# Will this change to a Trainium2 kernel pass its check?

The kernel runs 3 model parts in a row (bertb, ebf, cerebras) on the 8 cores of one Trainium2 chip. It is written with Tile and Bass and kept as a source tree under src/, which a build step joins into one file. The check builds it, runs it in the instruction-level simulator with the race detector on, and compares the outputs with a reference. The source before the change passes.

## The change

~~~diff
--- a/src/bertb/ffn.py
+++ b/src/bertb/ffn.py
@@ -1,5 +1,5 @@
 from src.bertb.config import LOC, WIDE
-from src.bertb.plan import ATT, B_DOWN, B_O
+from src.bertb.plan import ATT, B_DOWN, B_O, PE_VEC
 from src.common import stream
 from src.common.mm import accumulate, pair
 from src.common.types import ACT
@@ -11,10 +11,13 @@
         return [pair(k.arena, bank, 128)[:, b] for b in range(2)]
     return [k.arena.bank(bank, 64, 384, row0=64 * b) for b in range(2)]
 def pads(k, n):
-    k.nc.gpsimd.memset(k.t["rows1"][:], 0.0).then_inc(k.s.pool, 1)
+    k.nc.gpsimd.wait_ge(k.s.pe, PE_VEC)
     for name in ("recv", "x1T", "hidT"):
         k.nc.gpsimd.memset(k.t[name][:, :, LOC:], 0.0).then_inc(k.s.pool, 1)
-    return n._replace(pool=n.pool + 4)
+    return n._replace(pool=n.pool + 3)
+def zero_rows(k, n):
+    k.nc.gpsimd.memset(k.t["rows1"][:], 0.0).then_inc(k.s.pool, 1)
+    return n._replace(pool=n.pool + 1)
 def residual(k):
     nc, s, t = k.nc, k.s, k.t
     nc.tensor.wait_ge(s.first["own"], 64)
@@ -26,12 +29,12 @@
             part = slice(384 * b, 384 * b + 384)
             accumulate(nc, ps, [(t["ident"][0:rows, 0:m], t["own"][0:rows, i, part])], stop=False)
             accumulate(nc, ps, [(t["ones"][:, 0:m], t["rows0"][:, B_O + 384 * b : B_O + 384 * b + 384])], start=False, stop=False)
-def project(k, n):
+def project(k, n, pool):
     nc, s, t = k.nc, k.s, k.t
     wo = [k.u[f"bertb_wo{h}"] for h in range(2)]
     for w in wo:
         stream.arrived(nc.tensor, s, w)
-    nc.tensor.wait_ge(s.pool, n.pool)
+    nc.tensor.wait_ge(s.pool, pool)
     for i in ORDER:
         nc.tensor.wait_ge(s.rx["mix0b" if i == 0 else "mix0a"], 16)
         for r in range(8):
--- a/src/common/consts.py
+++ b/src/common/consts.py
@@ -18,7 +18,7 @@
         ],
     )
 def load_id(nc, s, t):
-    nc.gpsimd.dma_start(out=t["pid"][:], in_=bass.AP(nc.partition_id_tensor, 0, [[0, 128], [1, 1]])).then_inc(s.first["pid"], 16)
+    nc.sync.dma_start(out=t["pid"][:], in_=bass.AP(nc.partition_id_tensor, 0, [[0, 128], [1, 1]])).then_inc(s.first["pid"], 16)
 def emit(nc, s, n, t):
     nc.vector.memset(t["rows0"][:], 0.0).then_inc(s.dve, 1)
     nc.vector.memset(t["vec_rows"][:], 0.0).then_inc(s.dve, 1)
--- a/src/schedule.py
+++ b/src/schedule.py
@@ -40,9 +40,9 @@
             cerebras(k, n, pid)
         store(tc, outs, dram, t)
 def first_loads(k):
+    consts.load_id(k.nc, k.s, k.t)
     load.first_sync(k)
     load.first_act(k)
-    consts.load_id(k.nc, k.s, k.t)
 def bertb(k, pid):
     nc, s, t = k.nc, k.s, k.t
     n = consts.emit(nc, s, Counts(), t)
@@ -56,14 +56,16 @@
     n = project.frames(k, n)
     n = project.emit(k, n)
     n = attend.emit(k, n)
+    n = ffn.pads(k, n)
     n = attend.send_segs(k, n)
     n = attend.send_rest(k, n)
-    n = ffn.pads(k, n)
+    padded = n.pool
+    n = ffn.zero_rows(k, n)
     load.late_sync(k)
     ebf_load.rows(k, n.pool)
     ffn.residual(k)
     n = vec.transpose(nc, s, n, k.arena, t["vec_rows"], t["ident"], t["vec"], 4)
-    n = ffn.project(k, n)
+    n = ffn.project(k, n, padded)
     stream.load(nc, s, [u for u in k.u.values() if bertb_plan.PE_OUT < u.after <= ebf_plan.PE_ATTEND])
     n = norms.norm_a(k, n)
     n = taps.gate(k, n)
~~~

## Review

The diff makes pads wait on s.pe reaching PE_VEC and moves it ahead of attend.send_segs, while rows1 is zeroed later in zero_rows. Where is PE_VEC defined, and which lines touch rows1, x1T, hidT, recv and pid across src/?

~~~text
$ grep -rnE 'PE_VEC|"rows1"|"x1T"|"hidT"|"recv"|"pid"|s\.pool\b|n\.pool|pool=' src
src/ebf/norm_in.py:9:    norm.stats(nc, s, n.dve, n.pool, halves(x), t["stat"], LOC, 16, EPS, t["par"], shift=False)
src/ebf/norm_in.py:10:    norm.apply(nc, s, n.dve + 3, n.pool + 2, t["xhat"][:], x, t["stat"], LOC, 16)
src/ebf/norm_in.py:21:    return n._replace(dve=n.dve + 10, pool=n.pool + 2, act=n.act + 6, pe=n.pe + 2)
src/ebf/hand.py:13:    norm.stats(nc, s, n.dve, n.pool, halves(x), t["stat"], m, 0, EPS, t["par"], shift=False)
src/ebf/hand.py:14:    norm.apply(nc, s, n.dve + 3, n.pool + 2, t["xhat3"][:], x, t["stat"], m, 0)
src/ebf/hand.py:15:    return n._replace(dve=n.dve + 4, pool=n.pool + 2)
src/ebf/mlp.py:11:    norm.stats(nc, s, n.dve, n.pool, x, t["stat"], OWN, 0, EPS, t["par"], shift=False)
src/ebf/mlp.py:12:    norm.apply(nc, s, n.dve + 3, n.pool + 2, halves(t["xhat2"][:]), x, t["stat"], OWN, 0)
src/ebf/mlp.py:15:    return n._replace(dve=n.dve + 4, pool=n.pool + 2, act=n.act + 1)
src/ebf/mlp.py:48:        accumulate(nc, ps, [(t["ones"][:, 0:128], t["rows1"][:, B_DOWN + 384 * b : B_DOWN + 384 * b + 384])], start=False, stop=False)
src/ebf/project.py:33:    nc.tensor.wait_ge(s.pool, n.pool)
src/ebf/project.py:37:        accumulate(nc, ps, [(t["ones"][:, 0:128], t["rows1"][:, B_V + 384 * b : B_V + 384 * b + 384])], stop=False)
src/ebf/merge.py:49:        accumulate(nc, ps, [(t["ones"][:, 0:128], t["rows1"][:, B_MERGE + 384 * b : B_MERGE + 384 * b + 384])], start=False, stop=False)
src/ebf/merge.py:62:    nc.tensor.wait_ge(s.pool, n.pool)
src/ebf/gate.py:29:    return n._replace(pe=n.pe + 26, act=n.act + 24, dve=n.dve + 5, pool=n.pool + 1)
src/ebf/gate.py:53:    nc.gpsimd.tensor_tensor(t["var_g"][:, 1:2], t["var_g"][:, 0:1], t["par"][0:LOC, 4:5], ALU.pow).then_inc(s.pool, 1)
src/ebf/gate.py:54:    nc.vector.wait_ge(s.pool, n.pool + 1)
src/ebf/plan.py:28:            ("rows1", [128, 2304], BF16, 0),
src/ebf/taps.py:6:    k.nc.gpsimd.wait_ge(k.s.pool, n.pool)
src/ebf/taps.py:8:    k.nc.gpsimd.tensor_scalar(b_q, b_q, 0.125, None, ALU.mult).then_inc(k.s.pool, 1)
src/ebf/taps.py:10:    return n._replace(pool=n.pool + 13)
src/ebf/taps.py:13:    k.nc.gpsimd.tensor_scalar(mid, mid, 1.0, None, ALU.add).then_inc(k.s.pool, 1)
src/ebf/taps.py:14:    k.nc.gpsimd.wait_ge(k.s.pool, n.pool + 1)
src/ebf/taps.py:16:    return n._replace(pool=n.pool + 13)
src/ebf/taps.py:18:    k.nc.gpsimd.memset(k.t["ones_f"][:], 1.0).then_inc(k.s.pool, 1)
src/ebf/taps.py:20:        k.nc.gpsimd.memset(k.t[name][..., first:], 0.0).then_inc(k.s.pool, 1)
src/ebf/taps.py:21:    k.nc.gpsimd.wait_ge(k.s.pool, n.pool + 4)
src/ebf/taps.py:22:    k.nc.gpsimd.tensor_copy(k.t["sel"][:, 0:OWN].rearrange("p (g q) -> p g q", g=3), own(k.t["ident"][0:LOC, 0:LOC])).then_inc(k.s.pool, 1)
src/ebf/taps.py:23:    return n._replace(pool=n.pool + 5)
src/ebf/taps.py:25:    k.nc.gpsimd.wait_ge(k.s.pool, n.pool)
src/ebf/taps.py:26:    k.nc.gpsimd.memset(k.t["prob"][96:128], 0.0).then_inc(k.s.pool, 1)
src/ebf/taps.py:27:    k.nc.gpsimd.wait_ge(k.s.pool, n.pool + 1)
src/ebf/taps.py:28:    return n._replace(pool=n.pool + 1)
src/ebf/taps.py:32:        k.nc.gpsimd.memset(k.t[name][:, :, OWN:], 0.0).then_inc(k.s.pool, 1)
src/ebf/taps.py:33:    return n._replace(pool=n.pool + 2)
src/ebf/taps.py:39:        k.nc.gpsimd.tensor_tensor(t[out][:, c], eye, tap.unsqueeze(2).broadcast_to(shape), ALU.mult).then_inc(k.s.pool, 1)
src/ebf/attend.py:70:    k.nc.scalar.wait_ge(k.s.pool, n.pool)
src/ebf/load.py:10:    nc.sync.wait_ge(s.pool, pool)
src/ebf/load.py:12:        nc.sync.dma_start(out=k.t["rows1"][0:1, col : col + 768], in_=bass.AP(k.ins[name], 0, [[768, 1], [1, 768]])).then_inc(s.first["row1"], 16)
src/schedule.py:63:    ebf_load.rows(k, n.pool)
(116 lines in all)
~~~

The result was cut at 40 of 116 lines: it placed rows1 in src/ebf/plan.py line 28 but did not show PE_VEC's definition or the bertb lines. Which lines under src/bertb set PE_VEC and use s.pool, x1T, hidT and recv?

~~~text
$ grep -rnE 'PE_VEC|"x1T"|"hidT"|"recv"|s\.pool\b|gpsimd|PE_[A-Z]+ *=' src/bertb
src/bertb/output.py:4:    k.nc.gpsimd.wait_ge(k.s.dve, n.dve)
src/bertb/project.py:10:    nc.gpsimd.wait_ge(s.pool, n.pool)
src/bertb/project.py:12:        nc.gpsimd.memset(t[name][64:128, :], 0.0).then_inc(s.pool, 1)
src/bertb/project.py:13:    nc.gpsimd.wait_ge(s.pool, n.pool + 4)
src/bertb/project.py:15:        nc.gpsimd.memset(t["vab"][:, :, head, HEAD:], 1.0).then_inc(s.pool, 1)
src/bertb/project.py:16:    nc.gpsimd.wait_ge(s.pool, n.pool + 6)
src/bertb/project.py:18:        nc.gpsimd.memset(t[name][64:65, :], 1.0).then_inc(s.pool, 1)
src/bertb/project.py:74:    k.nc.tensor.wait_ge(k.s.pool, 4)
src/bertb/plan.py:18:        ("recv", [128, 8, WIDE], BF16, 59200),
src/bertb/plan.py:37:        ("x1T", [128, 6, WIDE], BF16, 18432),
src/bertb/plan.py:38:        ("hidT", [128, 24, WIDE], BF16, 20736),
src/bertb/plan.py:44:PE_PROJECT, PE_ATTEND, PE_VEC, PE_OUT, PE_NORM, PE_UP, PE_DOWN, PE_END = 0, 16, 19, 22, 24, 28, 52, 57
src/bertb/ffn.py:14:    k.nc.gpsimd.memset(k.t["rows1"][:], 0.0).then_inc(k.s.pool, 1)
src/bertb/ffn.py:15:    for name in ("recv", "x1T", "hidT"):
src/bertb/ffn.py:16:        k.nc.gpsimd.memset(k.t[name][:, :, LOC:], 0.0).then_inc(k.s.pool, 1)
src/bertb/ffn.py:34:    nc.tensor.wait_ge(s.pool, n.pool)
src/bertb/ffn.py:40:                op = accumulate(nc, ps, [(t["recv"][:, r, COLS[i]], w)], start=False, stop=r == 7)
src/bertb/ffn.py:53:        accumulate(nc, ps, [(weights(c), t["x1T"][:, c, 0:LOC]) for c in range(6)], after=free).then_inc(s.pe, 1)
src/bertb/ffn.py:56:        nc.scalar.activation(out=t["hidT"][:, h, 0:LOC], in_=ps, func=ACT.Gelu_apprx_tanh, bias=bias).then_inc(s.act, 1)
src/bertb/ffn.py:66:                accumulate(nc, ps[:, 128 * c : 128 * c + 128], [(t["x1T"][:, 3 * b + c, COLS[i]], t["ident"][:])], start=False, stop=False)
src/bertb/ffn.py:76:                op = accumulate(nc, ps, [(t["hidT"][:, h, COLS[i]], part)], start=False, stop=h == 23)
src/bertb/attend.py:89:            nc.vector.wait_ge(s.pool, n.pool + 1)
src/bertb/attend.py:123:    nc.tensor.wait_ge(s.pool, 12)
src/bertb/attend.py:164:    nc.gpsimd.wait_ge(s.att["mv"], 2)
src/bertb/attend.py:165:    nc.gpsimd.wait_ge(s.pool, n.pool)
src/bertb/attend.py:167:    nc.gpsimd.tensor_copy(t["send"][0:64, :, 64:].rearrange("p r (g q) -> p g r q", g=3), segs).then_inc(s.pool, 1)
src/bertb/attend.py:168:    nc.gpsimd.wait_ge(s.att["mv"], 3)
src/bertb/attend.py:169:    nc.gpsimd.wait_ge(s.pool, n.pool + 1)
src/bertb/attend.py:174:    nc.gpsimd.wait_ge(s.att["mv"], 4)
src/bertb/attend.py:175:    nc.gpsimd.tensor_copy(t["send"][0:64, :, 0:64], t["mixa"][:, 0:SEG0].rearrange("p (r q) -> p r q", r=8)).then_inc(s.pool, 1)
src/bertb/attend.py:176:    nc.gpsimd.wait_ge(s.att["mv"], 5)
src/bertb/attend.py:177:    nc.gpsimd.wait_ge(s.pool, n.pool + 1)
src/bertb/attend.py:181:    exchange.scatter(k, k.t["recv"][:, :, cols], k.t["send"][:, :, cols], sem, "R p S f -> S p R f")
src/bertb/load.py:9:    k.nc.gpsimd.wait_ge(k.s.dve, 1)
src/bertb/load.py:12:        k.nc.gpsimd.dma_start(out=k.t["rows0"][0:1, 192 * i : 192 * i + 192], in_=b).then_inc(k.s.first["row"], 16)
src/bertb/norms.py:17:    nc.vector.wait_ge(s.pool, n.pool + 2 + shift)
src/bertb/norms.py:34:    outs = [t["x1T"][:, c, 64:184] for c in range(6)]
src/bertb/norms.py:51:                nc.vector.tensor_scalar(t["x1T"][:, chunk, 0:64], src, gain[chunk], bias[chunk], ALU.mult, ALU.add).then_inc(s.dve, 1)
src/bertb/norms.py:80:    nc.vector.wait_ge(s.pool, n.pool)
~~~

src/bertb/plan.py line 44 sets PE_VEC to 19, between PE_ATTEND 16 and PE_OUT 22; src/bertb/attend.py line 89 has the vector engine waiting for n.pool + 1, and lines 164 to 177 hold gpsimd copies that count on s.pool. In that function, which pool increment does line 89 expect, and what is ordered by it?

~~~text
$ cat -n src/bertb/attend.py | sed -n '60,139p'
60	    if e >= RING:
61	        nc.scalar.wait_ge(att["av"], e - RING + 1)
62	    nc.scalar.activation(out=k.t["pt"][:, e % RING, 0:nq], in_=k.arena.bank(3 + e % 3, 128, nq), func=ACT.Exp).then_inc(att["ex"], 1)
63	def product(k, c, i):
64	    nc, att = k.nc, k.s.att
65	    head, _, nq = CHUNKS[c]
66	    e = N_KEY * c + i
67	    values, exps = k.t["vab"][:, i, "ab".index(head), :], k.t["pt"][:, e % RING, 0:nq]
68	    accumulate(
69	        nc, k.arena.bank(mix_bank(c), 128, nq), [(values, exps)], start=i == 0, stop=i == N_KEY - 1, after=(att["ex"], e + 1)
70	    ).then_inc(att["av"], 1)
71	def log_sum(k, n, c):
72	    nc, s, att, t = k.nc, k.s, k.s.att, k.t
73	    nq = CHUNKS[c][2]
74	    nc.scalar.wait_ge(att["av"], N_KEY * (c + 1))
75	    if c:
76	        nc.scalar.wait_ge(att["mv"], c)
77	    nc.scalar.activation(out=t["rinv"][:, 0:nq], in_=k.arena.bank(mix_bank(c), 64, nq, row0=64), func=ACT.Ln).then_inc(s.act, 1)
78	def inverse(k, n, c):
79	    rinv = k.t["rinv"][:, 0 : CHUNKS[c][2]]
80	    k.nc.scalar.wait_ge(k.s.act, n.act + 2 * c + 1)
81	    k.nc.scalar.activation(out=rinv, in_=rinv, func=ACT.Exp, scale=-1.0).then_inc(k.s.act, 1)
82	def mix(k, n, c):
83	    nc, s, att, t = k.nc, k.s, k.s.att, k.t
84	    head, q0, nq = CHUNKS[c]
85	    num, rinv = k.arena.bank(mix_bank(c), 64, nq), t["rinv"][:, 0:nq]
86	    nc.vector.wait_ge(s.act, n.act + 2 * c + 2)
87	    if head == "a":
88	        if q0 == 0:
89	            nc.vector.wait_ge(s.pool, n.pool + 1)
90	        nc.vector.tensor_tensor(t["mixa"][:, q0 : q0 + nq], num, rinv, ALU.mult).then_inc(att["mv"], 1)
91	        return
92	    dve = n.dve + 2 * (c // 2 - 1)
93	    for half in range(2):
94	        nc.vector.tensor_scalar(t["kept"][:, half, 0:nq], rinv, t["par"][0:64, 1 - half : 2 - half], None, ALU.mult).then_inc(s.dve, 1)
95	    for half in range(2):
96	        nc.vector.wait_ge(s.dve, dve + 1 + half)
97	        out = t["send"][64:128]
98	        if q0 == 0:
99	            out, by = out[:, :, 32 * half : 32 * half + 32], lambda ap: ap.rearrange("p (r q) -> p r q", r=8)
100	        else:
101	            out = out[:, :, 64:].rearrange("p r (g q) -> p g r q", g=3)[:, :, :, 20 * half : 20 * half + 20]
102	            by = lambda ap: ap.rearrange("p (g r q) -> p g r q", g=3, r=8)
103	        op = nc.vector.tensor_tensor(out, by(num), by(t["kept"][:, half, 0:nq]), ALU.mult)
104	    op.then_inc(att["mv"], 1)
105	PIECES = [(c, u, piece) for c in range(len(CHUNKS)) for u in range(len(units(c))) for piece in range(3)]
106	EARLY = 12
107	def step(j):
108	    return (j - EARLY) * 25 // 30 if j < 42 else 26 + (j - 42) * 3 // 2
109	def ahead(c, i):
110	    out = [(score, *PIECES[j]) for j in range(EARLY, len(PIECES)) if step(j) == N_KEY * c + i]
111	    if i in (5, 6) and c + 1 < len(CHUNKS):
112	        u = len(units(c + 1))
113	        out += [(turn, c + 1, j) for j in range(u) if (j == u - 1) == (i == 6)]
114	    return out
115	def run(k, item):
116	    item[0](k, *item[1:])
117	    if item[0] is score and item[3] == 2:
118	        negate(k, *item[1:3])
119	def emit(k, n):
120	    nc, s = k.nc, k.s
121	    nc.tensor.wait_ge(s.act, n.act)
122	    nc.tensor.wait_ge(s.dve, n.dve)
123	    nc.tensor.wait_ge(s.pool, 12)
124	    nc.scalar.preload_act_table_set("natural_log_exp_and_others")
125	    nc.scalar.wait_ge(s.pe, n.pe)
126	    nc.vector.wait_ge(s.pe, n.pe)
127	    for edge in (slice(SEG0 - 4, SEG0), slice(T, T + 8)):
128	        nc.vector.memset(k.t["mixa"][:, edge], 0.0)
129	    for c in range(3):
130	        for piece in PIECES[4 * c : 4 * c + 4]:
131	            run(k, (score, *piece))
132	        project.values(k, n, c)
133	    turn(k, 0, 0)
134	    turn(k, 0, 1)
135	    row_copy(k, 0)
136	    n = project.half_of_b(k, n)
137	    nc.tensor.wait_ge(s.act, n.act + 3)
138	    n = n._replace(pe=n.pe + 3, act=n.act + 3)
139	    for e in range(3):
~~~

The grep of src/bertb showed gpsimd waits on s.pool at src/bertb/attend.py lines 165, 169 and 177 and the scatter into recv at line 181. What do send_segs, send_rest and the scatter wait for, and what count do they return?

~~~text
$ cat -n src/bertb/attend.py | sed -n '140,190p'
140	        turned(k, e)
141	    for c in range(len(CHUNKS)):
142	        for i in range(N_KEY):
143	            exponential(k, c, i)
144	            if i == 1 and c:
145	                log_sum(k, n, c - 1)
146	            if i == 3 and c:
147	                inverse(k, n, c - 1)
148	                mix(k, n, c - 1)
149	            for item in ahead(c, i):
150	                if item == (score, 2, 0, 0):
151	                    nc.tensor.wait_ge(s.dve, n.dve)
152	                run(k, item)
153	            if i == 6 and c + 1 < len(CHUNKS):
154	                row_copy(k, c + 1)
155	            product(k, c, i)
156	            if N_KEY * c + i + 3 < N_KEY * len(CHUNKS):
157	                turned(k, N_KEY * c + i + 3)
158	    log_sum(k, n, c)
159	    inverse(k, n, c)
160	    mix(k, n, c)
161	    return n._replace(act=n.act + 2 * len(CHUNKS), dve=n.dve + 4)
162	def send_segs(k, n):
163	    nc, s, t = k.nc, k.s, k.t
164	    nc.gpsimd.wait_ge(s.att["mv"], 2)
165	    nc.gpsimd.wait_ge(s.pool, n.pool)
166	    segs = windows(t["mixa"], SEG0 - 4, 40).rearrange("p (g r) q -> p g r q", g=3)
167	    nc.gpsimd.tensor_copy(t["send"][0:64, :, 64:].rearrange("p r (g q) -> p g r q", g=3), segs).then_inc(s.pool, 1)
168	    nc.gpsimd.wait_ge(s.att["mv"], 3)
169	    nc.gpsimd.wait_ge(s.pool, n.pool + 1)
170	    scatter(k, slice(64, LOC), "mix0a")
171	    return n._replace(pool=n.pool + 1)
172	def send_rest(k, n):
173	    nc, s, t = k.nc, k.s, k.t
174	    nc.gpsimd.wait_ge(s.att["mv"], 4)
175	    nc.gpsimd.tensor_copy(t["send"][0:64, :, 0:64], t["mixa"][:, 0:SEG0].rearrange("p (r q) -> p r q", r=8)).then_inc(s.pool, 1)
176	    nc.gpsimd.wait_ge(s.att["mv"], 5)
177	    nc.gpsimd.wait_ge(s.pool, n.pool + 1)
178	    scatter(k, slice(0, 64), "mix0b")
179	    return n._replace(pool=n.pool + 1)
180	def scatter(k, cols, sem):
181	    exchange.scatter(k, k.t["recv"][:, :, cols], k.t["send"][:, :, cols], sem, "R p S f -> S p R f")
~~~

Line 89 makes the vector engine wait for n.pool + 1 before it writes mixa from column 0; lines 164 to 167 show the segs copy on gpsimd, before the change the first s.pool increment after emit, reading mixa from SEG0 - 4, and emit returns pool unchanged at 161. Open hazards: mixa overwritten early; pads bytes still live at PE 19; pid's queue; project's lower count. Which CHUNKS order and columns do the head lines define?

~~~text
$ cat -n src/bertb/attend.py | sed -n '1,59p'
1	from src.bertb import project
2	from src.bertb.config import LOC, SEG0, T
3	from src.bertb.project import windows
4	from src.common import exchange
5	from src.common.mm import accumulate
6	from src.common.types import ACT, ALU, AX
7	CHUNKS = (("a", 1024, 256), ("a", 512, 512), ("b", 256, 480), ("a", 0, 512), ("b", 0, 256))
8	KEYS = ((0, 512), (512, 512), (1024, 256))
9	N_KEY = T // 128
10	N_UNIT = sum(-(-q // 128) for _, _, q in CHUNKS)
11	RING = 4
12	def units(c):
13	    _, q0, nq = CHUNKS[c]
14	    return [(q0 + u, min(128, nq - u)) for u in range(0, nq, 128)]
15	def unit0(c):
16	    return sum(len(units(i)) for i in range(c))
17	def mix_bank(c):
18	    return 7 - c % 2
19	def score(k, c, u, piece):
20	    nc, att = k.nc, k.s.att
21	    head, (q, m) = CHUNKS[c][0], units(c)[u]
22	    key, n = KEYS[piece]
23	    j = 3 * (unit0(c) + u) + piece
24	    ps = k.arena.bank(j % 3, m, n)
25	    pair = (k.t[f"q{head}"][:, q : q + m], k.t[f"k{head}"][:, key : key + n])
26	    accumulate(nc, ps, [pair], after=(att["mx"], j - 2) if j >= 3 else None).then_inc(att["sc"], 1)
27	    nc.vector.wait_ge(att["sc"], j + 1)
28	    nc.vector.tensor_reduce(k.t["pm"][0:m, j % 12 : j % 12 + 1], ps, AX.X, ALU.max).then_inc(att["mx"], 1)
29	def negate(k, c, u):
30	    nc, att = k.nc, k.s.att
31	    m, g = units(c)[u][1], unit0(c) + u
32	    nc.vector.wait_ge(att["mx"], 3 * g + 3)
33	    if g >= 8:
34	        nc.vector.wait_ge(att["rw"], g - 7)
35	    nc.vector.tensor_reduce(k.t["nm"][0:m, g % 8 : g % 8 + 1], k.t["pm"][0:m, 3 * g % 12 : 3 * g % 12 + 3], AX.X, ALU.max, negate=True).then_inc(att["nm"], 1)
36	def turn(k, c, u):
37	    nc, att = k.nc, k.s.att
38	    m, g = units(c)[u][1], unit0(c) + u
39	    nc.tensor.wait_ge(att["nm"], g + 1)
40	    if u == 0 and c >= 2:
41	        nc.tensor.wait_ge(att["mv"], c - 1)
42	    row = k.arena.bank(mix_bank(c), 1, m, 128 * u, row0=64)
43	    nc.tensor.matmul(row, k.t["nm"][0:m, g % 8 : g % 8 + 1], k.t["ident"][0:m, 0:m], start=True, stop=True).then_inc(att["rw"], 1)
44	def row_copy(k, c):
45	    head, q0, nq = CHUNKS[c]
46	    k.nc.scalar.wait_ge(k.s.att["rw"], unit0(c + 1))
47	    k.nc.scalar.copy(k.t[f"q{head}"][64:65, q0 : q0 + nq], k.arena.bank(mix_bank(c), 1, nq, row0=64)).then_inc(k.s.att["rc"], 1)
48	def turned(k, e):
49	    nc, att = k.nc, k.s.att
50	    c, i = e // N_KEY, e % N_KEY
51	    head, q0, nq = CHUNKS[c]
52	    if i == 0:
53	        nc.tensor.wait_ge(att["rc"], c + 1)
54	    keys, queries = k.t[f"k{head}"][:, 128 * i : 128 * i + 128], k.t[f"q{head}"][:, q0 : q0 + nq]
55	    accumulate(nc, k.arena.bank(3 + e % 3, 128, nq), [(keys, queries)], after=(att["ex"], e - 2) if e >= 3 else None).then_inc(att["st"], 1)
56	def exponential(k, c, i):
57	    nc, att = k.nc, k.s.att
58	    nq, e = CHUNKS[c][2], N_KEY * c + i
59	    nc.scalar.wait_ge(att["st"], e + 1)
~~~

The grep put recv at 59200, x1T at 18432 and hidT at 20736 in src/bertb/plan.py, the tiles that pads now clears from PE count 19. Which other tiles of that plan share those bytes?

~~~text
$ cat -n src/bertb/plan.py | sed -n '1,75p'
1	from concourse import bass
2	from src.bertb.config import D, HALF, LOC, T, WIDE
3	from src.common import arena as A
4	from src.common.stream import Unit, by_chunks
5	from src.common.types import BF16, F32
6	PAD = T + 8
7	def tensors(arena):
8	    first = [
9	        ("xs", [128, 10, D], BF16, 0),
10	        ("xT", [128, 6, PAD], BF16, 15360),
11	        ("wkqv", [128, 3, 6, 192], BF16, 30816),
12	        ("ka", [128, T], BF16, 42336),
13	        ("kb", [128, T], BF16, 44896),
14	        ("qa", [128, T], BF16, 47456),
15	        ("qbn", [64, PAD], BF16, 50016),
16	        ("qb", [128, 8 * HALF], BF16, 52608),
17	        ("vab", [128, 10, 2, 128], BF16, 54080),
18	        ("recv", [128, 8, WIDE], BF16, 59200),
19	        ("rows0", [128, 2112], BF16, 62272),
20	        ("own", [120, 2, D], BF16, 67136),
21	        ("gm_bm", [120, 2, D], BF16, 70208),
22	        ("pm", [128, 12], F32, 73280),
23	        ("nm", [128, 16], BF16, 73344),
24	        ("y0a", [128, 384], BF16, 73568),
25	        ("y0b", [120, D], BF16, 75104),
26	    ]
27	    over_xs = [
28	        ("pt", [128, 4, 512], BF16, 0),
29	        ("mixa", [64, PAD], BF16, 4096),
30	        ("send", [128, 8, LOC], BF16, 6688),
31	        ("rinv", [64, 512], F32, 9632),
32	        ("kept", [64, 2, 480], F32, 11680),
33	    ]
34	    ffn = [
35	        ("zhat0", [128, 384], BF16, 15392),
36	        ("zhat1", [120, D], BF16, 16896),
37	        ("x1T", [128, 6, WIDE], BF16, 18432),
38	        ("hidT", [128, 24, WIDE], BF16, 20736),
39	        ("tmp0", [128, 384], F32, 15392),
40	        ("gm_bm0", [128, 2, 384], BF16, 33024),
41	        ("tmp1", [120, D], F32, 29952),
42	    ]
43	    return A.table(arena, A.WORK, A.END, first + over_xs + ffn)
44	PE_PROJECT, PE_ATTEND, PE_VEC, PE_OUT, PE_NORM, PE_UP, PE_DOWN, PE_END = 0, 16, 19, 22, 24, 28, 52, 57
45	ATT = {"sc": 48, "mx": 48, "nm": 16, "rw": 16, "rc": 5, "st": 50, "ex": 50, "av": 50, "mv": 5}
46	B_KQV, B_O, B_DOWN = 0, 576, 1344
47	def units(ins):
48	    wo, up, down = ins["bertb_w_o"], ins["bertb_w_up"], ins["bertb_w_down"]
49	    lo, hi = slice(0, 64), slice(64, 128)
50	    out = []
51	    for h in range(2):
52	        a = bass.AP(wo, 128 * h * D, [[D, 64], [192 * D, 4], [1, D]])
53	        b = bass.AP(wo, 64 * D, [[D, 64], [192 * D, 4], [1, D]])
54	        out.append(Unit(f"bertb_wo{h}", [128, 4, D], [(lo, a), (hi, b)], PE_NORM))
55	    for b in range(4):
56	        src = up[:, 768 * b : 768 * b + 768].rearrange("(k p) n -> p k n", p=128)
57	        out.append(Unit(f"bertb_up{b}", [128, 6, 768], by_chunks(src, 3), PE_UP + 6 * b + 6))
58	    for b in range(4):
59	        src = down[768 * b : 768 * b + 768, :].rearrange("(k p) n -> p k n", p=128)
60	        out.append(Unit(f"bertb_down{b}", [128, 6, D], by_chunks(src, 3), PE_DOWN + b + 2))
61	    return out
~~~

The diff moves the pid load to the sync queue and keeps its increment on s.first. Which lines in src/ touch pid or that semaphore, and where are SEG0, LOC, WIDE and windows set?

~~~text
$ grep -rnE '"pid"|load_id|def windows|(SEG0|LOC|WIDE)\b.*= |PE_PROJECT|PE_VEC|windows\(' src
src/ebf/config.py:5:LOC = 3 * WIN
src/ebf/project.py:64:        ps, free = k.arena.bank(6 + m % 2, 128, LOC), (s.act, n.act + m - 1) if m >= 2 else None
src/ebf/gate.py:23:        ps, free = k.arena.bank(i % 4, 128, LOC), (s.act, n.act + i - 3) if i >= 4 else None
src/ebf/plan.py:14:PE_PROJECT = PE_ATTEND + 7
src/ebf/plan.py:15:PE_MERGE = PE_PROJECT + 8
src/ebf/plan.py:80:        out.append(Unit(f"ebf_out{b}", [128, 6, D], by_chunks(rows("out", D * b, D * b + D), 3), PE_PROJECT))
src/ebf/attend.py:18:        op = accumulate(nc, ps[:, 256 * g : 256 * g + 256], [(t["flip"][0:LOC, :], window)], start=g != 1, stop=False, after=None if g else free)
src/schedule.py:45:    consts.load_id(k.nc, k.s, k.t)
src/common/consts.py:14:            ("pid", [128, 1], U32, 3872),
src/common/consts.py:20:def load_id(nc, s, t):
src/common/consts.py:21:    nc.gpsimd.dma_start(out=t["pid"][:], in_=bass.AP(nc.partition_id_tensor, 0, [[0, 128], [1, 1]])).then_inc(s.first["pid"], 16)
src/common/consts.py:35:    nc.vector.wait_ge(s.first["pid"], 16)
src/common/consts.py:36:    nc.vector.tensor_copy(pid_f[:], t["pid"][:]).then_inc(s.dve, 1)
src/common/consts.py:37:    nc.vector.tensor_scalar(t["bit"][:], t["pid"][:], 1, None, ALU.bitwise_and).then_inc(s.dve, 1)
src/common/sems.py:17:FIRST = ("pid", "wk", "wq", "wv", "x0", "x1", "x2", "x3", "x4", "vec", "row", "rows0", "xpad", "own", "bcast", "bcast0", "pbpad", "row1", "row2", "vec2", "xs2", "ebf_bias0", "ebf_bias1")
src/cerebras/plan.py:7:PE_PROJECT = before.PE_END
src/cerebras/plan.py:8:PE_ATTEND = PE_PROJECT + 6
src/cerebras/plan.py:56:        out.append(Unit(f"cerebras_{name}", [128, 12, 256], parts, PE_PROJECT + 2 * i + 2))
src/bertb/config.py:10:SEG0 = 512
src/bertb/config.py:11:LOC = 64 + SEGS * WIN
src/bertb/config.py:13:WIDE = 64 + 128
src/bertb/project.py:104:        (out[:, 256:].rearrange("p (w q) -> p w q", w=24), lambda half: windows(k.t["qbn"], SEG0 - 4 + 20 * half, 20)),
src/bertb/project.py:112:def windows(tensor, first, width):
src/bertb/plan.py:44:PE_PROJECT, PE_ATTEND, PE_VEC, PE_OUT, PE_NORM, PE_UP, PE_DOWN, PE_END = 0, 16, 19, 22, 24, 28, 52, 57
src/bertb/ffn.py:51:        ps, free = k.arena.bank(h % 4, 128, LOC), (s.act, n.act + h - 3) if h >= 4 else None
src/bertb/attend.py:166:    segs = windows(t["mixa"], SEG0 - 4, 40).rearrange("p (g r) q -> p g r q", g=3)
~~~

CHUNKS line 7 makes chunk 3 ("a", 0, 512), so line 90 writes mixa columns 0 to 511, while line 166 reads from SEG0 - 4 = 508: the zeroed edge overlaps. Plan lines 10, 37 and 38 put x1T and hidT inside xT. pid is awaited at consts.py line 35 and read at lines 36 and 37. In project, which s.pe increment follows the last xT read, and what does windows span?

~~~text
$ cat -n src/bertb/project.py | sed -n '50,118p'
50	def evacs(i):
51	    return i // 2 + 1 + 2 * (i // 4) + (SELECT if i % 2 == 0 and i >= 4 else 0)
52	def chunk(k, n, c):
53	    nc, s, t = k.nc, k.s, k.t
54	    lo, size = CHUNKS[c]
55	    done = min(4 * c + 4, 10)
56	    for j in range(2):
57	        g = 2 * c + j
58	        if c == 0:
59	            nc.tensor.wait_ge(s.dve, n.dve + 2 + 4 + 2 * j)
60	        if j == 0:
61	            nc.tensor.wait_ge(s.act, n.act + done // 2 + g)
62	            nc.tensor.wait_ge(s.dve, n.dve + done // 2 + g + (SELECT if c else 0))
63	        ps = k.arena.bank(4 + g % 4, 128, size)
64	        accumulate(nc, ps, [(t["wkqv"][:, j, i, 0:128], t["xT"][:, i, lo : lo + size]) for i in range(6)], stop=False)
65	        bias = t["rows0"][:, B_KQV + 192 * j : B_KQV + 192 * j + 128]
66	        accumulate(nc, ps, [(bias, t["ones"][:, 0:size])], start=False).then_inc(s.pe, 1)
67	        nc.vector.wait_ge(s.pe, n.pe + done + g + 1)
68	        nc.scalar.wait_ge(s.pe, n.pe + done + g + 1)
69	        a, b = (t["ka"], t["kb"]) if j == 0 else (t["qa"], t["qbn"])
70	        scale = 0.125 if j else 1.0
71	        nc.vector.tensor_scalar(a[0:64, lo : lo + size], ps[0:64], scale, None, ALU.mult).then_inc(s.dve, 1)
72	        nc.scalar.activation(out=b[0:64, lo : lo + size], in_=ps[64:128], func=ACT.Copy, scale=scale).then_inc(s.act, 1)
73	def emit(k, n):
74	    k.nc.tensor.wait_ge(k.s.pool, 4)
75	    for c in range(3):
76	        transposes(k, n, 4 * c, min(4 * c + 4, 10))
77	        if c == 0:
78	            select(k, n._replace(dve=n.dve + 2))
79	        chunk(k, n, c)
80	    return n._replace(pe=n.pe + 16, act=n.act + 11, dve=n.dve + 11 + SELECT)
81	def values(k, n, c):
82	    nc, s, t = k.nc, k.s, k.t
83	    lo, size = CHUNKS[c]
84	    tiles = size // 128
85	    if c == 2:
86	        nc.tensor.wait_ge(s.act, n.act + 1)
87	    for i in range(tiles):
88	        ps = k.arena.bank(4 + c % 2, 128, 128, 128 * i)
89	        accumulate(nc, ps, [(t["xT"][:, j, lo + 128 * i : lo + 128 * i + 128], t["wkqv"][:, 2, j, 0:128]) for j in range(6)], stop=False)
90	        op = accumulate(nc, ps, [(t["ones"][:, 0:128], t["rows0"][:, B_KQV + 384 : B_KQV + 512])], start=False)
91	    op.then_inc(s.pe, 1)
92	    nc.scalar.wait_ge(s.pe, n.pe + c + 1)
93	    v = k.arena.bank(4 + c % 2, 128, size).rearrange("p (i h c) -> p i h c", i=tiles, h=2)
94	    nc.scalar.copy(t["vab"][:, 4 * c : 4 * c + tiles, :, 0:HEAD], v).then_inc(s.act, 1)
95	def half_of_b(k, n):
96	    nc, s, par = k.nc, k.s, k.t["par"]
97	    nc.vector.memset(k.t["qbn"][:, T:], 0.0).then_inc(s.dve, 1)
98	    nc.vector.wait_ge(s.act, n.act)
99	    nc.vector.wait_ge(s.dve, n.dve + 1)
100	    out = k.t["qb"][0:64, :]
101	    tokens = k.t["qbn"][:, 0:SEG0].rearrange("p (r q) -> p r q", r=8)
102	    parts = (
103	        (out[:, 0:256].rearrange("p (r q) -> p r q", r=8), lambda half: tokens[:, :, 32 * half : 32 * half + 32]),
104	        (out[:, 256:].rearrange("p (w q) -> p w q", w=24), lambda half: windows(k.t["qbn"], SEG0 - 4 + 20 * half, 20)),
105	    )
106	    for dst, src in parts:
107	        nc.vector.tensor_scalar(dst, src(0), par[0:64, 1:2], None, ALU.mult).then_inc(s.dve, 1)
108	    for i, (dst, src) in enumerate(parts):
109	        nc.vector.wait_ge(s.dve, n.dve + 2 + i)
110	        nc.vector.scalar_tensor_tensor(dst, src(1), par[0:64, 0:1], dst, ALU.mult, ALU.add).then_inc(s.dve, 1)
111	    return n._replace(dve=n.dve + 5)
112	def windows(tensor, first, width):
113	    rows, cols = tensor.shape
114	    return bass.AP(tensor, first, [[cols, rows], [32, 24], [1, width]])
~~~

The lines read so far leave line 89 satisfied by the first pads memset, whose semaphore is the one the segs copy increments. Does the library describe how the race detector orders a wait against increments?

~~~text
$ grep -rnE '([Rr]ace.?(detect|check)|happens.before|vector.clock|[Ss]emaphore.{0,20}race|race condition)' docs
(library or docs, not printed)
~~~

project.py lines 64 and 89 read xT, and line 91 raises s.pe to 19 after the third values call, so pads waits for those reads. Which library files describe how increments reaching a wait order accesses?

~~~text
$ grep -rnE '(SemaphoreRace|SemRace|class .*Race|DataRace|race_detect|def .*race)' lib/concourse
(library or docs, not printed)
~~~

That listing pointed to lib/concourse/race_detector.pyi, where lines 41 and 42 name a general race exception and a semaphore race as its subclass. What do the stub's lines on waits, increments and clocks say?

~~~text
$ grep -rnE 'wait|increment|clock|semaphore|order' lib/concourse/race_detector.pyi
(library or docs, not printed)
~~~

The gpsimd order is set by the diff in schedule.py; the counts at line 89 and in pads depend on what n holds there. Which calls stand before attend.emit, and which between it and the residual code?

~~~text
$ cat -n src/schedule.py | sed -n '38,82p'
38	            n = bertb(k, pid)
39	            n = ebf(k, n, pid)
40	            cerebras(k, n, pid)
41	        store(tc, outs, dram, t)
42	def first_loads(k):
43	    load.first_sync(k)
44	    load.first_act(k)
45	    consts.load_id(k.nc, k.s, k.t)
46	def bertb(k, pid):
47	    nc, s, t = k.nc, k.s, k.t
48	    n = consts.emit(nc, s, Counts(), t)
49	    load.first_pool(k)
50	    load.rows_sync(k)
51	    load.own_sync(k, pid)
52	    vec.load(nc, s, k.ins, t["vec_rows"])
53	    cer_load.columns(k, pid)
54	    ebf_load.position_bias(k)
55	    stream.load(nc, s, [u for u in k.u.values() if u.after <= bertb_plan.PE_OUT])
56	    n = project.frames(k, n)
57	    n = project.emit(k, n)
58	    n = attend.emit(k, n)
59	    n = attend.send_segs(k, n)
60	    n = attend.send_rest(k, n)
61	    n = ffn.pads(k, n)
62	    load.late_sync(k)
63	    ebf_load.rows(k, n.pool)
64	    ffn.residual(k)
65	    n = vec.transpose(nc, s, n, k.arena, t["vec_rows"], t["ident"], t["vec"], 4)
66	    n = ffn.project(k, n)
67	    stream.load(nc, s, [u for u in k.u.values() if bertb_plan.PE_OUT < u.after <= ebf_plan.PE_ATTEND])
68	    n = norms.norm_a(k, n)
69	    n = taps.gate(k, n)
70	    n = taps.merge(k, n)
71	    before_up = n
72	    ffn.up(k, n)
73	    n = ffn.down(k, before_up)
74	    n = norms.norm_m1(k, n, bertb_plan.PE_DOWN + 1)
75	    return taps.select(k, n)
76	def ebf(k, n, pid):
77	    n = norm_in.emit(k, n)
78	    n = ebf_project.keys(k, n)
79	    n = ebf_project.values(k, n)
80	    ebf_project.send(k, n)
81	    n = taps.prob_rows(k, n)
82	    n = norms.norm_m0(k, n, bertb_plan.PE_END)
~~~

schedule.py lines 58 to 61 show pads after both sends before the change. At line 89, is the mixa overwrite still ordered after the segs copy on the changed kernel?

## Verdict

1. The change puts the three pads memsets, each raising s.pool by 1, between attend.emit and send_segs, behind s.pe >= PE_VEC (19). It also moves the rows1 memset into zero_rows, lowers project's pool count and moves pid to the sync queue.
2. Before: attend.py line 89 holds the vector engine at n.pool + 1 before chunk 3, ("a", 0, 512), writes mixa columns 0 to 511 (line 90). The increment that met it was the segs copy (line 167), which reads mixa from SEG0 - 4 = 508 (line 166), including the zeroed edge 508 to 511 (lines 127, 128).
3. Now: emit still uses the old n.pool, so the recv memset meets n.pool + 1. The segs copy raises the count to n.pool + 4. Chunk 3's other waits (lines 74 to 86) are on scalar, tensor and mv counts; in the lines read, none depends on the copy. The gpsimd read and vector write of columns 508 to 511 are unordered.
4. Pads bytes: x1T and hidT lie over xT, but the last xT read at project.py line 89 precedes the increment to 19 at line 91. recv starts at 59200, where vab ends.
5. project's lower count still covers pads and both sends; ebf/load.py line 10 takes the count after zero_rows.
6. pid: consts.py line 35 still waits for its DMA. first_sync was not read, so its queue order stays open, likely harmless.
7. Step 3 weighs most: a data race on mixa, although the copy likely finishes first in time.

Forecast: data race.

## The check

~~~text
tile_stack_bertb_ebf_cerebras.py: 43 modules, 2059 lines
E   concourse.bass_interp.WorkerRaceCondition: Worker process crashed during simulation: 1 (exit code 1), 2 (exit code 1), 3 (exit code 1), 4 (exit code 1), 5 (exit code 1), 6 (exit code 1), 7 (exit code 1), 8 (exit code 1)
E   Worker 1 raised bass_rust.RaceCondition: Single-core race (core 0)
E   WRITE(timed_kernel/mixa_122) without proper synchronization with prior op READ(timed_kernel/mixa_122) which is Pool instruction #24, but this WRITE is only synchronized with Pool instructions through #21.
E   Prior Instruction I-1167 :  PL TensorCopy wait:S[pool]>=15 out=[dt.bfloat16@timed_kernel/send_123_set+64:[[1472, 64], [40, 3], [184, 8], [1, 40]]] in=[dt.bfloat16@timed_kernel/mixa_122_set+508:[[1288, 64], [32, 24], [1, 40]]]  update:S[pool]++1 layer=timed_kernel
E   Current Instruction I-1119 : DVE TensorTensor wait:S[pool]>=13 out=[dt.bfloat16@timed_kernel/mixa_122_set:[[1288, 64], [1, 512]]] in=[dt.float32@psum_set+3072:[[4096, 64], [1, 512]], dt.float32@timed_kernel/rinv_124_set:[[512, 64], [1, 512]]] op=AluOpType.mult  update:S[att_mv]++1 layer=timed_kernel
E   Prior READ AP: PhysicalAccessPattern(ap=[[1288, 64], [32, 24], [1, 40]], offset=508, dtype=dt.bfloat16, dynamic_ap_info=None, memref='timed_kernel/mixa_122', memsetref='timed_kernel/mixa_122_set', shape_register=None, bass_ap=None)
E   Current WRITE AP: PhysicalAccessPattern(ap=[[1288, 64], [1, 512]], offset=0, dtype=dt.bfloat16, dynamic_ap_info=None, memref='timed_kernel/mixa_122', memsetref='timed_kernel/mixa_122_set', shape_register=None, bass_ap=None)
E   Shadow view of prior READ:488
E   Shadow view of current WRITE:524
E   Prior Instruction Traceback:
E     File "test_sim_stack_bertb_ebf_cerebras.py", line 1161, in test_tile_stack_bertb_ebf_cerebras
E       _rtest()
E     File "test_sim_stack_bertb_ebf_cerebras.py", line 867, in test_tile_stack_bertb_ebf_cerebras
E       _ret = tile_stack_bertb_ebf_cerebras_kernel(tc, ins, outs)
E     File "src/main.py:15, in tile_stack_bertb_ebf_cerebras_kernel
E       schedule__run(tc, ins, outs)
E     File "src/schedule.py:38, in schedule__run
E       n = schedule__bertb(k, pid)
E     File "src/schedule.py:60, in schedule__bertb
E       n = bertb_attend__send_segs(k, n)
E     File "src/bertb/attend.py:167, in bertb_attend__send_segs
E       nc.gpsimd.tensor_copy(t["send"][0:64, :, 64:].rearrange("p r (g q) -> p g r q", g=3), segs).then_inc(s.pool, 1)
E   Current Instruction Traceback:
E     File "test_sim_stack_bertb_ebf_cerebras.py", line 1161, in test_tile_stack_bertb_ebf_cerebras
E       _rtest()
E     File "test_sim_stack_bertb_ebf_cerebras.py", line 867, in test_tile_stack_bertb_ebf_cerebras
E       _ret = tile_stack_bertb_ebf_cerebras_kernel(tc, ins, outs)
E     File "src/main.py:15, in tile_stack_bertb_ebf_cerebras_kernel
E       schedule__run(tc, ins, outs)
E     File "src/schedule.py:38, in schedule__run
E       n = schedule__bertb(k, pid)
E     File "src/schedule.py:58, in schedule__bertb
E       n = bertb_attend__emit(k, n)
E     File "src/bertb/attend.py:148, in bertb_attend__emit
E       bertb_attend__mix(k, n, c - 1)
E     File "src/bertb/attend.py:90, in bertb_attend__mix
E       nc.vector.tensor_tensor(t["mixa"][:, q0 : q0 + nq], num, rinv, common_types__ALU.mult).then_inc(att["mv"], 1)
E   caused by RuntimeError: in instruction I-1119: OpDebugInfo(OpDebugInfoData { op_name: None, tensorizer_id: None, filename: Some("tile_stack_bertb_ebf_cerebras.py"), lineno: Some(466), bass_funcname: Some("bertb_attend__mix"), kernel_name: Some("test_tile_stack_bertb_ebf_cerebras:timed_kernel"), 
E   (The other workers' errors are in this exception's `raised`, and on stderr.)
1 failed
~~~

## Finding the cause

The run answered the question: the chunk 3 write waits S[pool]>=13, is ordered only through Pool instruction 21, and the segs copy that waits for 15 is instruction 24. For the patch, only line 89's count looks wrong so far. In project.py, what do frames and select add to s.pool and which engines touch xT before PE count 19?

~~~text
$ cat -n src/bertb/project.py | sed -n '1,50p'
1	from concourse import bass
2	from src.bertb.config import HEAD, SEG0, T
3	from src.bertb.plan import B_KQV
4	from src.common.mm import accumulate
5	from src.common.types import ACT, ALU
6	CHUNKS = ((0, 512), (512, 512), (1024, 256))
7	SELECT = 8
8	def frames(k, n):
9	    nc, s, t = k.nc, k.s, k.t
10	    nc.gpsimd.wait_ge(s.pool, n.pool)
11	    for name in ("qa", "ka", "kb", "qb"):
12	        nc.gpsimd.memset(t[name][64:128, :], 0.0).then_inc(s.pool, 1)
13	    nc.gpsimd.wait_ge(s.pool, n.pool + 4)
14	    for head in range(2):
15	        nc.gpsimd.memset(t["vab"][:, :, head, HEAD:], 1.0).then_inc(s.pool, 1)
16	    nc.gpsimd.wait_ge(s.pool, n.pool + 6)
17	    for name in ("ka", "kb"):
18	        nc.gpsimd.memset(t[name][64:65, :], 1.0).then_inc(s.pool, 1)
19	    return n._replace(pool=n.pool + 8)
20	def select(k, n):
21	    nc, s, par = k.nc, k.s, k.t["par"]
22	    rows = k.t["rows0"][0:1, B_KQV : B_KQV + 576].rearrange("p (i c) -> p i c", i=3)
23	    nc.vector.wait_ge(s.first["row"], 48)
24	    nc.vector.wait_ge(s.dve, n.dve)
25	    for i, (w, p) in enumerate([(rows, 1)] + [(k.t["wkqv"][:, i], 128) for i in range(3)]):
26	        if i:
27	            nc.vector.wait_ge(s.first["w" + "kqv"[i - 1]], 16)
28	        nc.vector.tensor_scalar(w[:, :, 0:64], w[:, :, 0:64], par[0:p, 1:2], None, ALU.mult).then_inc(s.dve, 1)
29	        nc.vector.wait_ge(s.dve, n.dve + 2 * i + 1)
30	        nc.vector.scalar_tensor_tensor(w[:, :, 0:64], w[:, :, 128:192], par[0:p, 0:1], w[:, :, 0:64], ALU.mult, ALU.add).then_inc(s.dve, 1)
31	def transposes(k, n, lo, hi):
32	    nc, s, t = k.nc, k.s, k.t
33	    for i in range(lo, hi):
34	        bank = i % 4
35	        nc.tensor.wait_ge(s.first[f"x{i // 2}"], 16)
36	        if i >= 4:
37	            nc.tensor.wait_ge(s.act if i % 2 else s.dve, (n.act if i % 2 else n.dve) + evacs(i - 4))
38	        for c in range(6):
39	            op = nc.tensor.transpose(k.arena.bank16(bank, 128, 128, 128 * c), t["xs"][:, i, 128 * c : 128 * c + 128], t["ident"][:])
40	        op.then_inc(s.pe, 1)
41	        src = k.arena.bank16(bank, 128, 768).rearrange("p (c q) -> p c q", c=6)
42	        dst = t["xT"][:, :, 128 * i : 128 * i + 128]
43	        pe = n.pe + i + 2 * (i // 4) + 1
44	        if i % 2:
45	            nc.scalar.wait_ge(s.pe, pe)
46	            nc.scalar.copy(dst, src).then_inc(s.act, 1)
47	        else:
48	            nc.vector.wait_ge(s.pe, pe)
49	            nc.vector.tensor_copy(dst, src).then_inc(s.dve, 1)
50	def evacs(i):
~~~

frames adds 8 to s.pool (lines 11 to 19), select works on rows0 and wkqv on the vector engine (lines 22 to 30) without raising s.pool, and xT is written by scalar and vector at lines 46 and 49, which the tensor engine awaits before its reads. Which other lines of src/ write xT or use xpad, which pads could now overtake?

~~~text
$ grep -rnE '"xT"|xpad' src
src/schedule.py:27:        shapes = {"y0": [1280, 768], "y1": [768, 768], "y1_all": [256, 768], "xpad": [264, 768], "pbpad": [12, ebf_plan.PB]}
src/schedule.py:32:        rest += [dram[x][:] for x in ("y1_all", "xpad", "pbpad")]
src/common/sems.py:17:FIRST = ("pid", "wk", "wq", "wv", "x0", "x1", "x2", "x3", "x4", "vec", "row", "rows0", "xpad", "own", "bcast", "bcast0", "pbpad", "row1", "row2", "vec2", "xs2", "ebf_bias0", "ebf_bias1")
src/bertb/project.py:42:        dst = t["xT"][:, :, 128 * i : 128 * i + 128]
src/bertb/project.py:64:        accumulate(nc, ps, [(t["wkqv"][:, j, i, 0:128], t["xT"][:, i, lo : lo + size]) for i in range(6)], stop=False)
src/bertb/project.py:89:        accumulate(nc, ps, [(t["xT"][:, j, lo + 128 * i : lo + 128 * i + 128], t["wkqv"][:, 2, j, 0:128]) for j in range(6)], stop=False)
src/bertb/plan.py:10:        ("xT", [128, 6, PAD], BF16, 15360),
src/bertb/load.py:33:    nc, s, x, own, pad = k.nc, k.s, k.ins["bertb_x"], k.t["own"], k.dram["xpad"]
src/bertb/load.py:35:    nc.sync.dma_start(out=pad[0:260, :], in_=x[last : last + 260, :]).then_inc(s.first["xpad"], 16)
src/bertb/load.py:36:    nc.sync.dma_start(out=pad[260:264, :], in_=x[0:4, :]).then_inc(s.first["xpad"], 16)
src/bertb/load.py:40:    nc.sync.wait_ge(s.first["xpad"], 32)
~~~

The grep showed the complete list of lines naming xT: it is written at project.py line 42's target and read at 64 and 89, and xpad is a DRAM buffer, so no further writer stands behind pads. Does raising the count in mix past the three pads increments restore the order on mixa?

The message names the DVE TensorTensor of attend.py line 90, waiting S[pool]>=13, which writes mixa columns 0 to 511 without an order after the Pool TensorCopy of line 167, which waits S[pool]>=15 and reads mixa from 508. Line 89 waits for n.pool + 1 with the n of emit, 12 + 1 = 13. Before the change that increment was the segs copy. The change's added call n = ffn.pads(k, n) ahead of send_segs in schedule.py puts three memset increments first, 13 to 15, so the recv memset meets the wait and the segs copy raises the count to 16. The write is credited only with Pool instructions through 21, while the copy is 24.

~~~diff
--- a/src/bertb/attend.py
+++ b/src/bertb/attend.py
@@ -86,7 +86,7 @@
     nc.vector.wait_ge(s.act, n.act + 2 * c + 2)
     if head == "a":
         if q0 == 0:
-            nc.vector.wait_ge(s.pool, n.pool + 1)
+            nc.vector.wait_ge(s.pool, n.pool + 4)
         nc.vector.tensor_tensor(t["mixa"][:, q0 : q0 + nq], num, rinv, ALU.mult).then_inc(att["mv"], 1)
         return
     dve = n.dve + 2 * (c // 2 - 1)
~~~

The vector engine then waits for 12 + 4 = 16, the segs copy's own increment, before it overwrites mixa. The copy needs only mv 2 and the pads, both reached before chunk 3's mix, so no cycle is expected. The check likely passes with unchanged values.

~~~text
tile_stack_bertb_ebf_cerebras.py: 43 modules, 2059 lines
Relative error of output 0 in the simulator: 3.541e-03
Relative error of output 1 in the simulator: 5.658e-03
Relative error of output 2 in the simulator: 6.468e-03
1 passed
~~~

## Why

In src/schedule.py the change calls ffn.pads ahead of attend.send_segs, so three memset increments of s.pool, 13 to 15, precede the segs copy's increment to 16. In src/bertb/attend.py, line 89 still waited for emit's n.pool + 1, which is 13, now met by the recv memset. The vector write of mixa columns 0 to 511 at line 90 was thus unordered with the gpsimd copy at line 167, which reads mixa from column 508. The first run raised RaceCondition on this pair; raising the count to n.pool + 4, the patch's one edit, made the check pass.

The mixa overwrite held where line 89's count was the segs copy's own increment, in the source before the change and in the patched version, and failed where an earlier memset's increment met that count.

Read before the verdict: src/bertb/attend.py:60-139, src/bertb/attend.py:140-190, src/bertb/attend.py:1-59, src/bertb/plan.py:1-75, src/bertb/project.py:50-118, src/schedule.py:38-82.
